# Will this change to a Trainium2 kernel pass its check?

The kernel runs 3 model parts in a row (siglip, confl, internlm) on the 8 cores of one Trainium2 chip. It is written with Tile and Bass and kept as a source tree under src/, which a build step joins into one file. The check builds it, runs it in the instruction-level simulator with the race detector on, and compares the outputs with a reference. The source before the change passes.

## The change

~~~diff
--- a/src/common/consts.py
+++ b/src/common/consts.py
@@ -1,6 +1,7 @@
 from concourse import mybir
 ALU = mybir.AluOpType
 AX = mybir.AxisListType
+EPS = (1e-06, 1e-05)
 def make(nc, a, s):
     p, v = nc.gpsimd, nc.vector
     ident, sel, gsum, selg, perm, fold = (a[n] for n in ("ident", "sel", "gsum", "selg", "perm", "fold"))
@@ -9,6 +10,10 @@
     p.affine_select(ident[:, :], ident[:, :], [[-1, 128]], ALU.is_equal, 0.0, base=0, channel_multiplier=1).then_inc(s.con_pool, 1)
     v.memset(sel[:, :, :], 0.0)
     v.memset(a["ones"][:, :], 1.0)
+    v.memset(a["ones1"][:, :], 1.0)
+    v.memset(a["eps"][:, :, 0:1], 0.0)
+    for i, eps in enumerate(EPS):
+        v.memset(a["eps"][:, i, 1:2], eps)
     v.wait_ge(s.con_pool, 1)
     v.drain()
     v.tensor_copy(a["ident32"][:, :], ident[:, :])
--- a/src/common/own.py
+++ b/src/common/own.py
@@ -1,7 +1,7 @@
 from concourse import mybir
 from src.common import exchange
 from src.common.exchange import ARRIVE
-from src.common.rsqrt import rsqrt
+from src.common.rsqrt import rsqrt1
 ALU = mybir.AluOpType
 BANK = 5
 BIAS = (0, 1, 4, 5, 6, 7)
@@ -13,13 +13,16 @@
     return (a["selh"], a["selgh"]) if k in DIRECT[h] and k in HALVED else (a["sel"], a["selg"])
 def stat(a, h):
     return a.bank[BANK + h][:, 500:502]
+def epsilon(nc, a, h, k, first):
+    return nc.tensor.matmul(stat(a, h), a["ones1"][:, :], a["eps"][:, int(k > 0), :], start=first, stop=False, skip_group_check=True)
 def seed(nc, a, s, h, k, W):
     t, ps, direct = nc.tensor, a.f32(BANK + h, W), k in DIRECT[h]
     t.wait_ge(s.own_dve[h], 2 * k + 2)
     t.wait_ge(s.own_act[h], sum(j < k for j in DIRECT[h]))
     if direct:
         t.matmul(ps, a["ident32"][:, :], a["xown"][:, h, 0:W], start=True, stop=False, skip_group_check=True)
-    t.matmul(ps, ones(a, h, k)[1][:, :], a["brow"][:, BIAS[k], 0:W], start=not direct, stop=False, skip_group_check=True)
+    epsilon(nc, a, h, k, not direct)
+    t.matmul(ps, ones(a, h, k)[1][:, :], a["brow"][:, BIAS[k], 0:W], start=False, stop=False, skip_group_check=True)
 def total(nc, a, s, h, k, W):
     t, ps, recv, sel = nc.tensor, a.f32(BANK + h, W), a[f"recv{h}"], ones(a, h, k)[0]
     for u in range(2):
@@ -46,17 +49,15 @@
     v.scalar_tensor_tensor(mv[:, 1:2], mv[:, 0:1], mv[:, 0:1], mv[:, 1:2], ALU.mult, ALU.add).then_inc(s.own_dve[h], 1)
 def average(nc, a, s, h, k):
     nc.tensor.wait_ge(s.own_dve[h], 2 * k + 3)
-    nc.tensor.matmul(stat(a, h), a["gsum"][:, :], a["mv"][:, h, :], start=True, stop=True, skip_group_check=True).then_inc(s.own_pe[h], 1)
-def moments(nc, a, s, h, k, eps):
+    nc.tensor.matmul(stat(a, h), a["gsum"][:, :], a["mv"][:, h, :], start=False, stop=True, skip_group_check=True).then_inc(s.own_pe[h], 1)
+def moments(nc, a, s, h, k):
     v, ps, tot = nc.vector, stat(a, h), a["tot"][:, h, :]
     v.wait_ge(s.own_pe[h], 2 * k + 3)
-    v.tensor_scalar(tot[:, 1:2], ps[:, 1:2], eps, None, ALU.add)
-    v.drain()
-    v.scalar_tensor_tensor(tot[:, 2:3], ps[:, 0:1], ps[:, 0:1], tot[:, 1:2], ALU.mult, ALU.subtract)
-    return ps[:, 0:1], rsqrt(v, tot[:, 2:3], a["nw"][:, h, :, 0:1])
-def normalize(nc, a, s, h, k, W, eps, gain, bias):
+    v.tensor_scalar(tot[:, 2:3], ps[:, 0:1], ps[:, 0:1], ps[:, 1:2], ALU.mult, ALU.subtract)
+    return ps[:, 0:1], rsqrt1(v, tot[:, 2:3], a["nw"][:, h, :])
+def normalize(nc, a, s, h, k, W, gain, bias):
     v, xn, tmp = nc.vector, a[f"xn{h}"][:, 0:W], a[f"tmp{h}"][:, 0:W]
-    mean, r = moments(nc, a, s, h, k, eps)
+    mean, r = moments(nc, a, s, h, k)
     v.scalar_tensor_tensor(tmp, place(a, h, k, W), mean, gain, ALU.subtract, ALU.mult)
     v.drain()
     v.scalar_tensor_tensor(xn, tmp, r, bias, ALU.mult, ALU.add)
--- a/src/common/plan.py
+++ b/src/common/plan.py
@@ -14,12 +14,13 @@
 def constants():
     yield chain(0, 2176, ("ident", BF, 128, 128), ("sel", BF, 128, 2, 32), ("gsum", F, 128, 128), ("selg", BF, 4, 128),
                 ("perm", BF, 128, 128), ("fold", F, 128, 32), ("ident32", F, 128, 128), ("junk", F, 128, 8), ("ones", F, 128, 1))
+    yield chain(208352, 208896, ("ones1", F, 1, 128), ("eps", F, 1, 2, 2))
     yield chain(2176, 11072, ("biasA", BF, 128, 9), ("gainA", F, 128, 9), ("vecS", F, 128, 64),
                 ("vecC", F, 128, 64), ("taps", F, 128, 17), ("brow", BF, 4, 8, 288), ("qkvb", F, 128, 6))
 def owner():
     both = lambda name, dtype, n: ((name + "0", dtype, 128, n), (name + "1", dtype, 128, n))
     yield chain(11072, 22528, ("xown", F, 128, 2, 288), *both("xn", BF, 288), *both("tmp", F, 288),
-                *both("hsend", BF, 288), ("st", F, 128, 2, 6), ("mv", F, 128, 2, 2), ("tot", F, 128, 2, 4), ("nw", F, 128, 2, 2, 4),
+                *both("hsend", BF, 288), ("st", F, 128, 2, 6), ("mv", F, 128, 2, 2), ("tot", F, 128, 2, 4), ("nw", F, 128, 2, 8),
                 *both("y0_", BF, 288), *both("y1_", BF, 256), ("y2", BF, 128, 256),
                 ("selh", BF, 128, 2, 32), ("selgh", BF, 4, 128))
 def exchange():
--- a/src/common/rsqrt.py
+++ b/src/common/rsqrt.py
@@ -1,19 +1,29 @@
 from concourse import mybir
+from concourse.dve_ops import TENSOR_TENSOR_REDUCE
 ALU = mybir.AluOpType
 I32 = mybir.dt.int32
 MAGIC, STEPS = 1593770737, (1.6214944486454441, 1.889883464723885)
+def guess(v, y, nx):
+    v.drain()
+    v.tensor_scalar(y.bitcast(I32), nx.bitcast(I32), -0.5, float(MAGIC - (1 << 30)), ALU.mult, ALU.add)
+def rsqrt1(v, nx, w):
+    y, p, t, u, r = (w[:, i : i + 1] for i in range(5))
+    guess(v, y, nx)
+    v.drain()
+    v.custom_op(TENSOR_TENSOR_REDUCE, out=p, in0=y, in1=y, s0=STEPS[0], s1=nx, accum_out=t)
+    v.drain()
+    v.custom_op(TENSOR_TENSOR_REDUCE, out=r, in0=t, in1=t, s0=STEPS[1], s1=p, accum_out=u)
+    v.drain()
+    v.tensor_scalar(r, y, t, u, ALU.mult, ALU.mult)
+    return r
 def rsqrt(v, nx, w):
     y, a = w[:, 0, :], w[:, 1, :]
-    v.drain()
-    v.tensor_scalar(y.bitcast(I32), nx.bitcast(I32), -0.5, float(MAGIC - (1 << 30)), ALU.mult, ALU.add)
+    guess(v, y, nx)
     for step in STEPS:
         v.drain()
-        if y.shape[1] == 1:
-            v.scalar_tensor_tensor(a, y, y, nx, ALU.mult, ALU.mult)
-        else:
-            v.tensor_tensor(a, y, y, ALU.mult)
-            v.drain()
-            v.tensor_tensor(a, a, nx, ALU.mult)
+        v.tensor_tensor(a, y, y, ALU.mult)
+        v.drain()
+        v.tensor_tensor(a, a, nx, ALU.mult)
         v.drain()
         v.scalar_tensor_tensor(y, a, step, y, ALU.add, ALU.mult)
     return y
--- a/src/confl/chain.py
+++ b/src/confl/chain.py
@@ -1,5 +1,5 @@
 from src.common import own
-from src.confl.config import EPS, W
+from src.confl.config import W
 MOVES = ((0, 0, 256, 0, 0), (1, 0, 32, 0, 256), (1, 32, 224, 1, 0), (2, 0, 64, 1, 224), (2, 64, 192, 2, 0), (3, 0, 96, 2, 192), (3, 96, 160, 3, 0))
 def collect(nc, a, s, h, k, factor, seeded=False):
     seeded or own.seed(nc, a, s, h, k, W)
@@ -14,8 +14,8 @@
     v.tensor_tensor(y[:, :], ps, x[:, 0:Ws], own.ALU.add).then_inc(s.y_dve, 1)
     t.wait_ge(s.y_dve, h + 1)
     for g, lo, n, src, first in MOVES:
-        i = t.matmul(ps[32 * g : 32 * g + 32, lo : lo + n], a["ident"][:, 32 * src : 32 * src + 32], y[:, first : first + n], start=True, stop=True, skip_group_check=True)
-    i.then_inc(s.hand_pe, 1)
+        t.matmul(ps[32 * g : 32 * g + 32, lo : lo + n], a["ident"][:, 32 * src : 32 * src + 32], y[:, first : first + n], start=True, stop=True, skip_group_check=True)
+    own.epsilon(nc, a, h, k, False).then_inc(s.hand_pe, 1)
     v.wait_ge(s.hand_pe, h + 1)
     v.tensor_copy(x[:, 0:W], ps[:, 0:W])
     v.drain()
@@ -24,10 +24,10 @@
     return a["normL"][:, 2 * n, :], a["normL"][:, 2 * n + 1, :]
 def settle(nc, a, s, h, k, n):
     own.average(nc, a, s, h, k)
-    own.normalize(nc, a, s, h, k, W, EPS, *norm(a, n))
+    own.normalize(nc, a, s, h, k, W, *norm(a, n))
 def final(nc, a, s, h, k):
     v, x, tmp, (gain, bias) = nc.vector, own.place(a, h, k, W), a[f"tmp{h}"][:, 0:W], norm(a, 4)
-    mean, r = own.moments(nc, a, s, h, k, EPS)
+    mean, r = own.moments(nc, a, s, h, k)
     v.scalar_tensor_tensor(tmp, x, mean, gain, own.ALU.subtract, own.ALU.mult)
     v.drain()
     v.scalar_tensor_tensor(a[f"y1_{h}"][:, :], tmp, r, bias, own.ALU.mult, own.ALU.add).then_inc(s.y_dve, 1)
--- a/src/internlm/spread.py
+++ b/src/internlm/spread.py
@@ -1,6 +1,6 @@
 from concourse import mybir
 from src.common import exchange
-from src.common.rsqrt import rsqrt
+from src.common.rsqrt import rsqrt1
 from src.internlm.config import EPS
 ALU = mybir.AluOpType
 BANK = 6
@@ -16,7 +16,7 @@
     v, tot, xn = nc.vector, a["tot"][:, 1, :], a["xn1"][:, 0:256]
     v.wait_ge(s.il_pe, 1)
     v.tensor_scalar(tot[:, 1:2], a.f32(BANK, 1), -1.0 / 256, -EPS, ALU.mult, ALU.add)
-    r = rsqrt(v, tot[:, 1:2], a["nw"][:, 1, :, 0:1])
+    r = rsqrt1(v, tot[:, 1:2], a["nw"][:, 1, :])
     v.drain()
     v.tensor_scalar(xn, a["y1_1"][:, :], r, None, ALU.mult)
     v.drain()
--- a/src/prologue.py
+++ b/src/prologue.py
@@ -29,8 +29,8 @@
 def weights(nc, a, s, stream, ins, rows):
     cplan.norm_rows(nc, s, ins, rows)
     nc.sync.wait_ge(s.gat[1], ARRIVE)
+    splan.load_rows(nc, a, s, stream, ins)
     splan.load_rest(nc, a, s, stream, ins)
-    splan.load_rows(nc, a, s, stream, ins)
     cplan.load(nc, a, stream, ins)
     cplan.norms(nc, a, s, rows)
 def later(nc, a, s, stream, ins):
--- a/src/schedule.py
+++ b/src/schedule.py
@@ -30,7 +30,6 @@
     warm(nc, a, 5, 4)
     schain.settle(nc, a, s, 0)
     own.launch(nc, a, s, 0, 0, 288)
-    cplan.load_gated(nc, a, s, ins, pid)
     schain.collect(nc, a, s, 1)
     warm(nc, a, 4, 4)
     schain.settle(nc, a, s, 1)
@@ -38,6 +37,7 @@
     warm(nc, a, 7, 4)
     up_bias = a["vecS"][:, vs.col["b_up"] : vs.col["b_up"] + 4], S("b_up_t")
     sff.up(nc, a, s, stream, 0, up_bias, {})
+    cplan.load_gated(nc, a, s, ins, pid)
     tables.loaded(nc, s, stream)
     tables.expand(nc, a, s, stream, a["taps"])
     cqkv.clear(nc, a, s)
--- a/src/siglip/attn.py
+++ b/src/siglip/attn.py
@@ -8,12 +8,10 @@
     mix = lambda hd, h: a["mixT"][0:DH, hd, h * 256 : h * 256 + 256]
     for sem in (s.qk_dve, s.qk_act, s.v_act, s.v_dve):
         nc.tensor.wait_ge(sem, 2)
-    for load in (plan.BO, plan.BD):
-        nc.tensor.wait_ge(*stream.at(load))
-    nc.vector.wait_ge(s.norm_in, 128)
     half0 = project(nc, a, s, stream, 0)
     attention.run(nc, a, s, 0, q, k, v, mix, lambda hd: a["qkvb"][0:DH, 4 + hd : 5 + hd], DH, 0, 5, {8: half0[0:3], 9: half0[3:6]})
     mlp.down(project(nc, a, s, stream, 1), {})
+    chain.loaded(nc, s, stream)
     chain.collect(nc, a, s, 0)
 def project(nc, a, s, stream, h):
     lhs = lambda m, u: a["mixT"][:, m, h * 256 + u * 128 : h * 256 + u * 128 + 128]
--- a/src/siglip/chain.py
+++ b/src/siglip/chain.py
@@ -1,10 +1,15 @@
 from src.common import own
-from src.siglip.config import EPS, W
+from src.siglip import plan
+from src.siglip.config import W
+def loaded(nc, s, stream):
+    for load in (plan.BO, plan.BD):
+        nc.tensor.wait_ge(*stream.at(load))
+    nc.vector.wait_ge(s.norm_in, 128)
 def collect(nc, a, s, h):
     own.seed(nc, a, s, h, 0, W)
     own.total(nc, a, s, h, 0, W)
     own.update(nc, a, s, h, 0, W)
 def settle(nc, a, s, h):
     own.average(nc, a, s, h, 0)
-    own.normalize(nc, a, s, h, 0, W, EPS, a["normS"][:, 0, :], a["normS"][:, 1, :])
+    own.normalize(nc, a, s, h, 0, W, a["normS"][:, 0, :], a["normS"][:, 1, :])
 
--- a/src/siglip/config.py
+++ b/src/siglip/config.py
@@ -1,5 +1,5 @@
 D, K, W = 1152, 9, 288
 DH, HEADS, QKV = 72, 2, 144
-SCALE, EPS = 0.11785113, 1e-06
+SCALE = 0.11785113
 FF = [128, 128, 128, 128, 26]
 
--- a/src/siglip/entry.py
+++ b/src/siglip/entry.py
@@ -1,6 +1,6 @@
 from concourse import bass, mybir
 from src.common import own
-from src.siglip.config import EPS, W
+from src.siglip.config import W
 ALU = mybir.AluOpType
 def load(nc, a, s, ins, pid):
     for t in range(4):
@@ -11,12 +11,13 @@
     nc.tensor.wait_ge(s.res_in[h], 32)
     for g in range(4):
         i = nc.tensor.matmul(a.f32(h, W)[32 * g : 32 * g + 32, :], a["ident"][r, r], a["x64"][r, W * g : W * g + W], start=True, stop=True, skip_group_check=True)
+    own.epsilon(nc, a, h, -1, True)
     i.then_inc(s.res_pe, 1)
     nc.vector.wait_ge(s.res_pe, h + 1)
     own.rows(nc, a, s, h, a.f32(h, W))
 def settle(nc, a, s, h):
     v = nc.vector
-    mean, r = own.moments(nc, a, s, h, -1, EPS)
+    mean, r = own.moments(nc, a, s, h, -1)
     v.drain()
     v.tensor_scalar(a[f"xn{h}"][:, :], a.f32(h, W), mean, r, ALU.subtract, ALU.mult)
     own.turn(nc, a, s, h, W)
~~~

## Review

The diff moves epsilon into PSUM columns 500:502 of bank 5 + h through own.epsilon and flips start flags in seed and average. Which lines of src/common/own.py set BANK, DIRECT, stat, rows, update and turn, and which instructions precede and follow the new matmul on that bank?

~~~text
$ cat -n src/common/own.py | sed -n '1,80p'
1	from concourse import mybir
2	from src.common import exchange
3	from src.common.exchange import ARRIVE
4	from src.common.rsqrt import rsqrt
5	ALU = mybir.AluOpType
6	BANK = 5
7	BIAS = (0, 1, 4, 5, 6, 7)
8	DIRECT = ((3, 4), (2, 3, 4, 5))
9	HALVED = (2, 5)
10	def place(a, h, k, W):
11	    return a.f32(BANK + h, W) if k in DIRECT[h] else a["xown"][:, h, 0:W]
12	def ones(a, h, k):
13	    return (a["selh"], a["selgh"]) if k in DIRECT[h] and k in HALVED else (a["sel"], a["selg"])
14	def stat(a, h):
15	    return a.bank[BANK + h][:, 500:502]
16	def seed(nc, a, s, h, k, W):
17	    t, ps, direct = nc.tensor, a.f32(BANK + h, W), k in DIRECT[h]
18	    t.wait_ge(s.own_dve[h], 2 * k + 2)
19	    t.wait_ge(s.own_act[h], sum(j < k for j in DIRECT[h]))
20	    if direct:
21	        t.matmul(ps, a["ident32"][:, :], a["xown"][:, h, 0:W], start=True, stop=False, skip_group_check=True)
22	    t.matmul(ps, ones(a, h, k)[1][:, :], a["brow"][:, BIAS[k], 0:W], start=not direct, stop=False, skip_group_check=True)
23	def total(nc, a, s, h, k, W):
24	    t, ps, recv, sel = nc.tensor, a.f32(BANK + h, W), a[f"recv{h}"], ones(a, h, k)[0]
25	    for u in range(2):
26	        t.wait_ge(s.sct[h][u], ARRIVE * (k + 1))
27	        for g in range(4):
28	            i = t.matmul(ps[32 * g : 32 * g + 32, :], sel[:, u, :], recv[:, u, g * W : g * W + W], start=False, stop=u == 1, skip_group_check=True)
29	    i.then_inc(s.own_pe[h], 1)
30	def add(nc, a, s, h, k, W, factor):
31	    v, x = nc.vector, a["xown"][:, h, 0:W]
32	    v.drain()
33	    v.wait_ge(s.own_pe[h], 2 * k + 2)
34	    if k not in DIRECT[h]:
35	        v.scalar_tensor_tensor(x, a.f32(BANK + h, W), factor, x, ALU.mult, ALU.add)
36	        v.drain()
37	def update(nc, a, s, h, k, W, factor=1.0):
38	    add(nc, a, s, h, k, W, factor)
39	    rows(nc, a, s, h, place(a, h, k, W))
40	def rows(nc, a, s, h, x):
41	    v, st, mv = nc.vector, a["st"][:, h, :], a["mv"][:, h, :]
42	    v.bn_stats(st, x)
43	    v.drain()
44	    v.bn_aggr(mv, st)
45	    v.drain()
46	    v.scalar_tensor_tensor(mv[:, 1:2], mv[:, 0:1], mv[:, 0:1], mv[:, 1:2], ALU.mult, ALU.add).then_inc(s.own_dve[h], 1)
47	def average(nc, a, s, h, k):
48	    nc.tensor.wait_ge(s.own_dve[h], 2 * k + 3)
49	    nc.tensor.matmul(stat(a, h), a["gsum"][:, :], a["mv"][:, h, :], start=True, stop=True, skip_group_check=True).then_inc(s.own_pe[h], 1)
50	def moments(nc, a, s, h, k, eps):
51	    v, ps, tot = nc.vector, stat(a, h), a["tot"][:, h, :]
52	    v.wait_ge(s.own_pe[h], 2 * k + 3)
53	    v.tensor_scalar(tot[:, 1:2], ps[:, 1:2], eps, None, ALU.add)
54	    v.drain()
55	    v.scalar_tensor_tensor(tot[:, 2:3], ps[:, 0:1], ps[:, 0:1], tot[:, 1:2], ALU.mult, ALU.subtract)
56	    return ps[:, 0:1], rsqrt(v, tot[:, 2:3], a["nw"][:, h, :, 0:1])
57	def normalize(nc, a, s, h, k, W, eps, gain, bias):
58	    v, xn, tmp = nc.vector, a[f"xn{h}"][:, 0:W], a[f"tmp{h}"][:, 0:W]
59	    mean, r = moments(nc, a, s, h, k, eps)
60	    v.scalar_tensor_tensor(tmp, place(a, h, k, W), mean, gain, ALU.subtract, ALU.mult)
61	    v.drain()
62	    v.scalar_tensor_tensor(xn, tmp, r, bias, ALU.mult, ALU.add)
63	    turn(nc, a, s, h, W)
64	def turn(nc, a, s, h, W):
65	    v, xn, K = nc.vector, a[f"xn{h}"][:, 0:W], W // 32
66	    v.drain()
67	    v.transpose(a[f"hsend{h}"][:, 0:W].rearrange("p (c t) -> p c t", c=K), xn.rearrange("p (q c) -> p c q", c=K)).then_inc(s.own_dve[h], 1)
68	def save(nc, a, s, h, k, W):
69	    nc.scalar.wait_ge(s.own_dve[h], 2 * k + 4)
70	    nc.scalar.copy(a["xown"][:, h, 0:W], place(a, h, k, W)).then_inc(s.own_act[h], 1)
71	def launch(nc, a, s, h, k, W, hold=True):
72	    nc.gpsimd.wait_ge(s.own_dve[h], 2 * k + 4)
73	    exchange.gather(nc, s, a[f"hall{h}"][:, :, 0:W], a[f"hsend{h}"][:, 0:W], s.gat[h])
74	    if hold:
75	        nc.gpsimd.wait_ge(s.gat[h], ARRIVE * (k + 2))
~~~

Lines 14 to 22 and 47 to 49 show that stat columns 500:502 share bank 5 + h with the 0:W sums, and average now depends on epsilon surviving. The diff moves cplan.load_gated in src/schedule.py near warm calls. Which bank do the warm calls hit between epsilon and average, and what stands before and after load_gated?

~~~text
$ cat -n src/schedule.py | sed -n '1,80p'
1	from concourse import mybir
2	from src import prologue
3	from src.common import outputs, own, plan, vectors
4	from src.common.arena import Arena
5	from src.common.sems import Sems
6	from src.common.stream import Stream
7	from src.common.warm import table, warm
8	from src.confl import attn, chain, conv, ff, tables
9	from src.confl import plan as cplan
10	from src.confl import qkv as cqkv
11	from src.internlm import keys, mix, scores, spread
12	from src.internlm import qkv as iqkv
13	from src.siglip import attn as sattn
14	from src.siglip import chain as schain
15	from src.siglip import ff as sff
16	from src.siglip import start
17	ACT = mybir.ActivationFunctionType
18	BF = mybir.dt.bfloat16
19	def blocks(nc, a, s, stream, ins, pid, vs, vc, vt, full):
20	    S, C = (lambda n: a["vecS"][:, vs.col[n] :]), (lambda n: a["vecC"][:, vc.col[n] :])
21	    C1 = lambda n: C(n)[:, 0:1]
22	    key = lambda c: keys.chunk(nc, a, s, stream, c, (4, 7))
23	    got = lambda h, k, factor, seeded=False: chain.collect(nc, a, s, h, k, factor, seeded)
24	    take = lambda h: chain.handover(nc, a, s, h, 1, 288)
25	    go = lambda h, k, n: chain.settle(nc, a, s, h, k, n)
26	    out = lambda h, k: own.launch(nc, a, s, h, k, 256)
27	    keep = lambda h, k: own.save(nc, a, s, h, k, 256)
28	    sattn.run(nc, a, s, stream)
29	    table(nc, a, ACT.Gelu_apprx_tanh, 0)
30	    warm(nc, a, 5, 4)
31	    schain.settle(nc, a, s, 0)
32	    own.launch(nc, a, s, 0, 0, 288)
33	    cplan.load_gated(nc, a, s, ins, pid)
34	    schain.collect(nc, a, s, 1)
35	    warm(nc, a, 4, 4)
36	    schain.settle(nc, a, s, 1)
37	    own.launch(nc, a, s, 1, 0, 288)
38	    warm(nc, a, 7, 4)
39	    up_bias = a["vecS"][:, vs.col["b_up"] : vs.col["b_up"] + 4], S("b_up_t")
40	    sff.up(nc, a, s, stream, 0, up_bias, {})
41	    tables.loaded(nc, s, stream)
42	    tables.expand(nc, a, s, stream, a["taps"])
43	    cqkv.clear(nc, a, s)
44	    sff.down(nc, a, s, stream, 0, {})
45	    sff.up(nc, a, s, stream, 1, up_bias, {3: lambda: take(0), 4: lambda: go(0, 1, 0)})
46	    sff.down(nc, a, s, stream, 1, {1: lambda: out(0, 1)})
47	    table(nc, a, ACT.Silu, 1)
48	    tables.turn(nc, a, s)
49	    warm(nc, a, 3, 4)
50	    up1 = lambda h, hooks: ff.up(nc, a, s, stream, h, "f1", 10 + 4 * h, 3, C("b_f1up"), cplan.F1UP, hooks)
51	    down1 = lambda h, hooks: ff.down(nc, a, s, stream, h, "f1", 10 + 4 * h, (24 + 4 * h, 16 + 4 * h, 8), cplan.F1DOWN, hooks)
52	    up1(0, {2: lambda: take(1), 3: lambda: go(1, 1, 0)})
53	    down1(0, {0: lambda: out(1, 1)})
54	    nc.tensor.wait_ge(s.tab_dve, 3)
55	    key(0)
56	    nc.tensor.wait_ge(s.up_act, 14)
57	    warm(nc, a, 4, 0)
58	    up1(1, {2: lambda: got(0, 2, 0.5), 3: lambda: go(0, 2, 1)})
59	    own.launch(nc, a, s, 0, 2, 256, False)
60	    down1(1, {})
61	    own.seed(nc, a, s, 1, 2, 256)
62	    nc.tensor.wait_ge(s.kt_act, 2)
63	    warm(nc, a, 5, 4)
64	    cqkv.project(nc, a, s, stream, 0, 4, (24, 8), C1, {0: lambda: got(1, 2, 0.5, True), 1: lambda: go(1, 2, 1)})
65	    out(1, 2)
66	    cqkv.rotate(nc, a, s, 0)
67	    warm(nc, a, 12, 5)
68	    cqkv.project(nc, a, s, stream, 1, 4, (24, 8), C1)
69	    table(nc, a, ACT.Exp, 2)
70	    cqkv.rotate(nc, a, s, 1)
71	    keep(1, 2)
72	    for h in range(2):
73	        outputs.send(nc, s, full[0], a[f"y0_{h}"][:, :], h, s.yout0)
74	    attn.run(nc, a, s, stream, 8, 4, (32, 24, 8), 3)
75	    table(nc, a, ACT.Sigmoid, 3)
76	    go(0, 3, 2)
77	    out(0, 3)
78	    key(1)
79	    keep(0, 3)
80	    got(1, 3, 1.0, True)
~~~

The diff adds the chain at 208352 to 208896 and reshapes nw, and its seed now relies on what a start flag does to the rest of a bank. Which lines in src set chains, arenas, banks and the warm helper, and which lines use nw, con_dve and load_rows?

~~~text
$ grep -rnE 'chain\([0-9]|def warm|\.bank\b|"nw"|load_gated|load_rows|load_rest|cplan\.load|con_dve|2[01][0-9]{4}|norm_in|def weights|prologue\.' src
src/prologue.py:22:    nc.tensor.wait_ge(s.con_dve, 1)
src/prologue.py:29:def weights(nc, a, s, stream, ins, rows):
src/prologue.py:32:    splan.load_rest(nc, a, s, stream, ins)
src/prologue.py:33:    splan.load_rows(nc, a, s, stream, ins)
src/prologue.py:34:    cplan.load(nc, a, stream, ins)
src/prologue.py:52:    cplan.load_last(nc, a, stream, ins, cplan.F2UP)
src/prologue.py:54:    cplan.load_last(nc, a, stream, ins, cplan.F2DOWN)
src/schedule.py:33:    cplan.load_gated(nc, a, s, ins, pid)
src/schedule.py:164:        pid = prologue.first(nc, a, s, stream, ins, vs, vc, vt)
src/schedule.py:165:        start.run(nc, a, s, stream, a["vecS"][:, vs.col["b_q"] :], lambda: prologue.columns(nc, a, s, vs, vt, vc))
src/schedule.py:166:        prologue.weights(nc, a, s, stream, ins, norms[:, :])
src/schedule.py:167:        prologue.later(nc, a, s, stream, ins)
src/internlm/spread.py:19:    r = rsqrt(v, tot[:, 1:2], a["nw"][:, 1, :, 0:1])
src/internlm/plan.py:20:def weights(nc, a, stream, ins, which):
src/internlm/scores.py:31:    return a.bank[1][:, 256:258]
src/internlm/qkv.py:29:            x = t.matmul(a.bank[bank][:, lo : lo + B], w, tokens.tile(a["hall1"], c, 1), start=c == 0, stop=c == K - 1)
src/common/warm.py:1:def warm(nc, a, n, bank):
src/common/arena.py:12:        self.bank = [nc.alloc_psum_tensor(f"bank{i}", [128, 512], F32) for i in range(BANKS)]
src/common/arena.py:21:        return [self.t[n][(slice(None),) * len(self.t[n].shape)] for n in names] + [self.bank[b][:, :] for b in banks]
src/common/arena.py:25:        return self.bank[i][:, 0:n]
src/common/arena.py:27:        return self.bank[i][:, :].bitcast(BF16)[:, 0:n]
src/common/consts.py:28:    v.tensor_scalar(a["selgh"][:, :], selg[:, :], 0.5, None, ALU.mult).then_inc(s.con_dve, 1)
src/common/plan.py:3:SLAB = 208896
src/common/plan.py:15:    yield chain(0, 2176, ("ident", BF, 128, 128), ("sel", BF, 128, 2, 32), ("gsum", F, 128, 128), ("selg", BF, 4, 128),
src/common/plan.py:17:    yield chain(2176, 11072, ("biasA", BF, 128, 9), ("gainA", F, 128, 9), ("vecS", F, 128, 64),
src/common/plan.py:21:    yield chain(11072, 22528, ("xown", F, 128, 2, 288), *both("xn", BF, 288), *both("tmp", F, 288),
src/common/plan.py:22:                *both("hsend", BF, 288), ("st", F, 128, 2, 6), ("mv", F, 128, 2, 2), ("tot", F, 128, 2, 4), ("nw", F, 128, 2, 2, 4),
src/common/plan.py:27:    yield chain(22528, 55296, *both("hall", 128, 8, 288), *both("part", 128, 2, 1152), *both("recv", 128, 2, 1152), *both("hid", 128, 5, 256))
src/common/plan.py:28:    yield chain(50176, 55296, ("y2all", BF, 128, 8, 256))
src/common/plan.py:29:    yield chain(31744, 40960, ("h1", BF, 128, 9, 512))
src/common/plan.py:30:    yield chain(50176, 55296, ("x64", BF, 64, 1152))
src/common/plan.py:32:    yield chain(55296, 67776, ("qT", BF, 128, 2, 512), ("kT", BF, 128, 2, 512), ("V", BF, 128, 4, 144), ("P", BF, 128, 3, 512),
src/common/plan.py:34:    yield chain(55296, 67776, ("rowS", BF, 1, 5632))
src/common/plan.py:35:    yield chain(67776, 86272, ("cs", BF, 128, 2, 4, 32), ("cexp", BF, 128, 8, 128), ("cosT", BF, 128, 512), ("sinT", BF, 128, 512),
src/common/plan.py:39:    yield chain(68288, 70336, ("inverse", BF, 128, 3, 128))
src/common/plan.py:40:    yield chain(67776, 86272, ("it1", F, 128, 256), ("it2", F, 128, 128), ("rot", F, 128, 128), ("prod", F, 128, 256), ("vT", BF, 128, 128),
src/common/plan.py:43:def weights():
src/common/plan.py:44:    yield chain(86272, 94464, ("normS", BF, 128, 2, 288), ("normL", BF, 128, 10, 256))
src/common/plan.py:45:    yield chain(94880, 128480, ("sw_qkv", BF, 128, 3, 9, 144), ("sw_o", BF, 128, 2, 1152), ("sw_up", BF, 128, 9, 538), ("sw_down", BF, 128, 5, 1152))
src/common/plan.py:46:    yield chain(94464, 102656, ("v0", BF, 128, 32, 128))
(62 lines in all)
~~~

Schedule lines 30 to 68 show warm arguments as count then bank, with line 67 the one on bank 5, and line 33 sits between launch and collect. The rest of the schedule decides whether anything stands between each seed and its average. In what order do keep, got, go, spread and warm run from line 81 on?

~~~text
$ cat -n src/schedule.py | sed -n '80,159p'
80	    got(1, 3, 1.0, True)
81	    go(1, 3, 2)
82	    out(1, 3)
83	    key(2)
84	    keep(1, 3)
85	    nc.tensor.wait_ge(s.dn_act, 28)
86	    nc.tensor.wait_ge(s.dn_dve, 12)
87	    warm(nc, a, 5, 2)
88	    conv.glu(nc, a, s, stream, 0, 5, C1)
89	    warm(nc, a, 4, 2)
90	    conv.glu(nc, a, s, stream, 1, 5, C1)
91	    table(nc, a, ACT.Silu, 4)
92	    nc.tensor.wait_ge(s.kt_act, 6)
93	    conv.taps(nc, a, s)
94	    iqkv.angles(nc, a)
95	    for c in (3, 4):
96	        keys.chunk(nc, a, s, stream, c, (2, 3))
97	    conv.norm(nc, a, s, C1)
98	    nc.tensor.wait_ge(s.kt_act, 10)
99	    for j, h in enumerate((1, 0)):
100	        conv.project(nc, a, s, stream, h, (40 + 4 * j, 28 + 2 * j, 12 + 2 * j), {})
101	        own.seed(nc, a, s, h, 4, 256)
102	    nc.tensor.wait_ge(s.cv_dve, 4)
103	    for h in (1, 0):
104	        got(h, 4, 1.0, True)
105	        go(h, 4, 3)
106	        out(h, 4)
107	        for c in (5, 6) if h else ():
108	            key(c)
109	        keep(h, 4)
110	    nc.tensor.wait_ge(s.dn_act, 32)
111	    nc.tensor.wait_ge(s.dn_dve, 16)
112	    warm(nc, a, 5, 2)
113	    up2 = lambda j, h, hooks: ff.up(nc, a, s, stream, h, "f2", 18 + 4 * j, 6, C("b_f2up"), cplan.F2UP, hooks)
114	    down2 = lambda j, h, hooks, later=None: ff.down(nc, a, s, stream, h, "f2", 18 + 4 * j, (48 + 4 * j, 32 + 4 * j, 16), cplan.F2DOWN, hooks, later)
115	    for t in range(2):
116	        iqkv.fold(nc, a, s, stream, C(f"ilm_g{t}"), t)
117	    up2(0, 1, {})
118	    down2(0, 1, {})
119	    own.seed(nc, a, s, 1, 5, 256)
120	    up2(1, 0, {3: lambda: got(1, 5, 0.5, True)})
121	    def last_norm():
122	        own.average(nc, a, s, 1, 5)
123	        chain.final(nc, a, s, 1, 5)
124	        spread.square(nc, a, s)
125	    def last_spread():
126	        spread.average(nc, a, s, 13)
127	        spread.normalize(nc, a, s)
128	    rest = []
129	    down2(1, 0, {0: last_norm, 2: last_spread}, rest)
130	    spread.launch(nc, a, s)
131	    nc.gpsimd.wait_ge(s.gat[1], 112)
132	    for send in rest:
133	        send()
134	    key(7)
135	    warm(nc, a, 20, 0)
136	def tail(nc, a, s, full):
137	    outputs.send(nc, s, full[2], a["y1_1"][:, :], 0, s.yout1)
138	    table(nc, a, ACT.Exp, 5)
139	    iqkv.project(nc, a, s, 7)
140	    iqkv.rotate(nc, a, s)
141	    scores.cached(nc, a, s, lambda: (own.seed(nc, a, s, 0, 5, 256), own.total(nc, a, s, 0, 5, 256)))
142	    scores.softmax(nc, a, s, lambda: own.add(nc, a, s, 0, 5, 256, 0.5))
143	    own.rows(nc, a, s, 0, own.place(a, 0, 5, 256))
144	    nc.sync.wait_ge(s.yout0, 16 * 8)
145	    nc.sync.wait_ge(s.il_pe, 8)
146	    nc.sync.nop().then_inc(s.fin, 1)
147	    nc.scalar.wait_ge(s.yout1, 16 * 4)
148	    nc.scalar.nop().then_inc(s.fin1, 1)
149	    own.average(nc, a, s, 0, 5)
150	    chain.final(nc, a, s, 0, 5)
151	def run(tc, ins, outs):
152	    nc = tc.nc
153	    ins = {n: t[(slice(None),) * len(t.shape)] for n, t in ins.items()}
154	    a = Arena(nc, plan.SLAB)
155	    for table in plan.tables():
156	        a.place(table)
157	    s, stream = Sems(tc), Stream(tc)
158	    vs, vc, vt = vectors.Vectors(), vectors.Vectors(), vectors.Vectors()
159	    rows = (outs[0], outs[1][0:256, :], outs[1][256:512, :])
~~~

The schedule shows go directly after got in lines 80 and 81 and in lines 104 and 105. The chain grep named arena.py for the banks. Which lines of src choose PSUM banks through f32, bf or BANK constants, and could any of them open a group in bank 5 or 6 inside a gap?

~~~text
$ grep -rnE 'a\.f32\(|a\.bf\(|a\.b16\(|a\.bank|BANK|def f32|start=True|warm\(|bank' src
src/prologue.py:23:    ps = a.f32(7, vs.w)
src/prologue.py:66:    ps = a.f32(7, vs.w)
src/prologue.py:71:        ps = a.f32((2, 4)[i], vec.w)
src/schedule.py:30:    warm(nc, a, 5, 4)
src/schedule.py:35:    warm(nc, a, 4, 4)
src/schedule.py:38:    warm(nc, a, 7, 4)
src/schedule.py:49:    warm(nc, a, 3, 4)
src/schedule.py:57:    warm(nc, a, 4, 0)
src/schedule.py:63:    warm(nc, a, 5, 4)
src/schedule.py:67:    warm(nc, a, 12, 5)
src/schedule.py:87:    warm(nc, a, 5, 2)
src/schedule.py:89:    warm(nc, a, 4, 2)
src/schedule.py:112:    warm(nc, a, 5, 2)
src/schedule.py:135:    warm(nc, a, 20, 0)
src/internlm/mix.py:6:    t, ps = nc.tensor, a.f32(7, 256)
src/internlm/mix.py:10:    t.matmul(ps, a["vN"][:, :], a["idiag"][:, :, :].rearrange("p g b -> p (g b)"), start=True, stop=False, skip_group_check=True)
src/internlm/mix.py:23:    for n, bank in enumerate((0, 1, 2, 3)):
src/internlm/mix.py:26:            x = t.matmul(a.f32(bank), a["mixI"][:, g * 128 : g * 128 + 128], a["iw_o"][:, g, cols], start=g == 0, stop=g == 1)
src/internlm/mix.py:30:        (eng.tensor_copy if n % 2 else eng.copy)(part[:, cols], a.f32(bank)).then_inc(sem, 1)
src/internlm/mix.py:39:    t, ps, recv, y2 = nc.tensor, a.f32(6, 256), flat(a["recv1"]), a["y2"]
src/internlm/mix.py:40:    t.matmul(ps, a["perm"][:, :], a["y1_1"][:, :], start=True, stop=False, skip_group_check=True)
src/internlm/spread.py:6:BANK = 6
src/internlm/spread.py:14:    nc.tensor.matmul(a.f32(BANK, 1), a["gsum"][:, :], a["mv"][:, 1, 0:1], start=True, stop=True).then_inc(s.il_pe, 1)
src/internlm/spread.py:18:    v.tensor_scalar(tot[:, 1:2], a.f32(BANK, 1), -1.0 / 256, -EPS, ALU.mult, ALU.add)
src/internlm/scores.py:8:    t, ps = nc.tensor, a.f32(2, 256)
src/internlm/scores.py:15:                x = t.matmul(fresh(a)[:, g : g + 1], a["prod"][:, g * B : g * B + B], a["ones"][:, 0:1], start=True, stop=True, skip_group_check=True)
src/internlm/scores.py:22:    t.transpose(a.b16(6, B), a["vT"][:, :], a["ident"][:, :]).then_inc(s.il_pe, 1)
src/internlm/scores.py:24:    nc.scalar.copy(a["vN"][:, :], a.b16(6, B)).then_inc(s.il_act, 1)
src/internlm/scores.py:27:        x = t.transpose(a.f32(3, 256)[:, g * 128 : g * 128 + 128], a["sT"][:, g * 128 : g * 128 + 128], a["ident32"][:, :])
src/internlm/scores.py:31:    return a.bank[1][:, 256:258]
src/internlm/scores.py:33:    v, sc = a.f32(3, 256).rearrange("p (g s) -> p g s", g=2), nc.scalar
src/internlm/scores.py:58:    pt = a.b16(4, 256)
src/internlm/qkv.py:26:    for m, (bank, lo) in enumerate(OUT):
src/internlm/qkv.py:29:            x = t.matmul(a.bank[bank][:, lo : lo + B], w, tokens.tile(a["hall1"], c, 1), start=c == 0, stop=c == K - 1)
src/internlm/qkv.py:32:    nc.scalar.copy(a["vT"][:, :], a.f32(7, B)).then_inc(s.il_act, 1)
src/internlm/qkv.py:46:    turn(nc, a, by_group(a.f32(0, 2 * B)), by_group(a["it1"][:, :]), q).then_inc(s.il_dve, 1)
src/internlm/qkv.py:48:    turn(nc, a, a.f32(1, B), a["it2"][:, 0:B], a["rot"][:, :])
src/internlm/keys.py:3:def chunk(nc, a, s, stream, c, banks):
src/internlm/keys.py:8:        ps, n = a.b16(banks[i]), 2 * c + i
src/internlm/keys.py:17:        src = a.b16(banks[i]).rearrange("p (r b q) -> p b q r", r=GROUP, b=plan.KB)
(99 lines in all)
~~~

The new epsilon matmul relies on what a start flag does to columns outside its own write in the same bank. No printed line says this yet. Where do the docs or the library describe the start flag, the pending zero region and accumulation in PSUM?

~~~text
$ grep -rnE 'zero.region|pending.zero|start=True|start_flag|has_written|accumulat.*bank|skip_group_check' docs
(library or docs, not printed)
~~~

Docs 02-psum.md lines 113 to 173, found by the grep, say a start flag clears written marks for the whole bank in each touched quadrant, silently when the check is skipped. The printed list stopped before common, confl and siglip. Hazards: bank 5 or 6 reused before average, slab end overlap, swapped loads, moved waits, moved load_gated. Which computed bank arguments exist?

~~~text
$ grep -rnE 'a\.(f32|b16)\([a-zA-Z(]|a\.bank\[[a-z]|[A-Z]*(BANK|OUT|UP|DN)S? = |bank\w* (=|in) |attention\.run|own\.(seed|average|total)|entry\.(rows|settle|sums|\w+)\(' src
src/prologue.py:9:    entry.load(nc, a, s, ins, pid)
src/prologue.py:71:        ps = a.f32((2, 4)[i], vec.w)
src/schedule.py:61:    own.seed(nc, a, s, 1, 2, 256)
src/schedule.py:101:        own.seed(nc, a, s, h, 4, 256)
src/schedule.py:119:    own.seed(nc, a, s, 1, 5, 256)
src/schedule.py:122:        own.average(nc, a, s, 1, 5)
src/schedule.py:141:    scores.cached(nc, a, s, lambda: (own.seed(nc, a, s, 0, 5, 256), own.total(nc, a, s, 0, 5, 256)))
src/schedule.py:149:    own.average(nc, a, s, 0, 5)
src/internlm/mix.py:23:    for n, bank in enumerate((0, 1, 2, 3)):
src/internlm/mix.py:26:            x = t.matmul(a.f32(bank), a["mixI"][:, g * 128 : g * 128 + 128], a["iw_o"][:, g, cols], start=g == 0, stop=g == 1)
src/internlm/mix.py:30:        (eng.tensor_copy if n % 2 else eng.copy)(part[:, cols], a.f32(bank)).then_inc(sem, 1)
src/internlm/spread.py:6:BANK = 6
src/internlm/spread.py:14:    nc.tensor.matmul(a.f32(BANK, 1), a["gsum"][:, :], a["mv"][:, 1, 0:1], start=True, stop=True).then_inc(s.il_pe, 1)
src/internlm/spread.py:18:    v.tensor_scalar(tot[:, 1:2], a.f32(BANK, 1), -1.0 / 256, -EPS, ALU.mult, ALU.add)
src/internlm/qkv.py:7:OUT = ((0, 0), (0, B), (1, 0), (7, 0))
src/internlm/qkv.py:29:            x = t.matmul(a.bank[bank][:, lo : lo + B], w, tokens.tile(a["hall1"], c, 1), start=c == 0, stop=c == K - 1)
src/internlm/keys.py:2:GROUP = 8
src/internlm/keys.py:8:        ps, n = a.b16(banks[i]), 2 * c + i
src/internlm/keys.py:17:        src = a.b16(banks[i]).rearrange("p (r b q) -> p b q r", r=GROUP, b=plan.KB)
src/common/warm.py:4:        nc.tensor.matmul(a.f32(bank), a["ident"][:, :], zeros, start=True, stop=True, skip_group_check=True)
src/common/arena.py:5:BANKS = 8
src/common/arena.py:12:        self.bank = [nc.alloc_psum_tensor(f"bank{i}", [128, 512], F32) for i in range(BANKS)]
src/common/mlp.py:10:        ps = a.f32((n + m) % 2, 256)
src/common/own.py:6:BANK = 5
src/common/own.py:11:    return a.f32(BANK + h, W) if k in DIRECT[h] else a["xown"][:, h, 0:W]
src/common/own.py:17:    t, ps, direct = nc.tensor, a.f32(BANK + h, W), k in DIRECT[h]
src/common/own.py:24:    t, ps, recv, sel = nc.tensor, a.f32(BANK + h, W), a[f"recv{h}"], ones(a, h, k)[0]
src/common/own.py:35:        v.scalar_tensor_tensor(x, a.f32(BANK + h, W), factor, x, ALU.mult, ALU.add)
src/common/attention.py:12:    nc.tensor.matmul(a.f32(SCORES[i % 3]), q(i % 2, i // 2), k(i % 2), start=True, stop=True).then_inc(s.at_s, 1)
src/common/attention.py:15:    nc.vector.tensor_reduce(a["sm"][:, i % 4, 0:1], a.f32(SCORES[i % 3]), AX.X, ALU.max, negate=True).then_inc(s.at_m, 1)
src/common/attention.py:21:    nc.scalar.activation(a["P"][:, i % 3, :], a.f32(SCORES[i % 3]), ACT.Exp, bias=sm[:, 0:1], accum_out=sm[:, 1:2]).then_inc(s.at_e, 1)
src/confl/chain.py:5:    seeded or own.seed(nc, a, s, h, k, W)
src/confl/chain.py:6:    own.total(nc, a, s, h, k, W)
src/confl/chain.py:9:    v, t, x, y, ps = nc.vector, nc.tensor, a["xown"][:, h, :], a[f"y0_{h}"], a.f32(own.BANK + h, Ws)
src/confl/chain.py:10:    own.seed(nc, a, s, h, k, Ws)
src/confl/chain.py:11:    own.total(nc, a, s, h, k, Ws)
src/confl/chain.py:26:    own.average(nc, a, s, h, k)
src/confl/attn.py:15:    attention.run(nc, a, s, n, q, k, v, mix, lambda hd: 0.0, DH, 64, 5, {0: [rest], 8: half0[0:2], 9: half0[2:4]})
src/confl/attn.py:18:        own.seed(nc, a, s, h, k0, W)
src/confl/conv.py:18:            x = t.matmul(a.f32(GLU[h][i], 256), w[:, i, c, :], tokens.half(hall, c), start=c == 0, stop=c == K - 1)
(70 lines in all)
~~~

The listing shows confl and common bank arguments, with mlp.py line 10 using banks 0 and 1, but was cut before siglip, so the entry gap remains open there. The diff places ones1 and eps at 208352, just below SLAB 208896 of plan.py line 3. Which chains reach past 208352?

~~~text
$ cat -n src/common/plan.py | sed -n '1,80p'
1	from concourse import mybir
2	BF, F = mybir.dt.bfloat16, mybir.dt.float32
3	SLAB = 208896
4	def chain(o, end, *items):
5	    out = {}
6	    for name, dtype, *shape in items:
7	        n = 4 if dtype == F else 2
8	        for s in shape[1:]:
9	            n *= s
10	        out[name] = (o, shape, dtype)
11	        o += -(-n // 32) * 32
12	    assert o <= end, (items[0][0], o, end)
13	    return out
14	def constants():
15	    yield chain(0, 2176, ("ident", BF, 128, 128), ("sel", BF, 128, 2, 32), ("gsum", F, 128, 128), ("selg", BF, 4, 128),
16	                ("perm", BF, 128, 128), ("fold", F, 128, 32), ("ident32", F, 128, 128), ("junk", F, 128, 8), ("ones", F, 128, 1))
17	    yield chain(2176, 11072, ("biasA", BF, 128, 9), ("gainA", F, 128, 9), ("vecS", F, 128, 64),
18	                ("vecC", F, 128, 64), ("taps", F, 128, 17), ("brow", BF, 4, 8, 288), ("qkvb", F, 128, 6))
19	def owner():
20	    both = lambda name, dtype, n: ((name + "0", dtype, 128, n), (name + "1", dtype, 128, n))
21	    yield chain(11072, 22528, ("xown", F, 128, 2, 288), *both("xn", BF, 288), *both("tmp", F, 288),
22	                *both("hsend", BF, 288), ("st", F, 128, 2, 6), ("mv", F, 128, 2, 2), ("tot", F, 128, 2, 4), ("nw", F, 128, 2, 2, 4),
23	                *both("y0_", BF, 288), *both("y1_", BF, 256), ("y2", BF, 128, 256),
24	                ("selh", BF, 128, 2, 32), ("selgh", BF, 4, 128))
25	def exchange():
26	    both = lambda name, *shape: ((name + "0", BF, *shape), (name + "1", BF, *shape))
27	    yield chain(22528, 55296, *both("hall", 128, 8, 288), *both("part", 128, 2, 1152), *both("recv", 128, 2, 1152), *both("hid", 128, 5, 256))
28	    yield chain(50176, 55296, ("y2all", BF, 128, 8, 256))
29	    yield chain(31744, 40960, ("h1", BF, 128, 9, 512))
30	    yield chain(50176, 55296, ("x64", BF, 64, 1152))
31	def scratch():
32	    yield chain(55296, 67776, ("qT", BF, 128, 2, 512), ("kT", BF, 128, 2, 512), ("V", BF, 128, 4, 144), ("P", BF, 128, 3, 512),
33	                ("PT", BF, 128, 2, 512), ("mixT", BF, 128, 2, 512), ("sm", F, 128, 4, 4))
34	    yield chain(55296, 67776, ("rowS", BF, 1, 5632))
35	    yield chain(67776, 86272, ("cs", BF, 128, 2, 4, 32), ("cexp", BF, 128, 8, 128), ("cosT", BF, 128, 512), ("sinT", BF, 128, 512),
36	                ("swap", BF, 128, 128), ("diag", BF, 128, 15, 128), ("uT", BF, 128, 526), ("qraw", BF, 128, 512), ("kraw", BF, 128, 512),
37	                ("vraw", BF, 128, 2, 256), ("rt", F, 128, 2, 256), ("sig", F, 128, 2, 256), ("cst", F, 128, 4, 6), ("cmv", F, 128, 4, 2),
38	                ("csq", F, 128, 2, 4), ("ctot", F, 128, 2, 4), ("cstall", F, 128, 8, 8), ("cn", BF, 128, 4, 128))
39	    yield chain(68288, 70336, ("inverse", BF, 128, 3, 128))
40	    yield chain(67776, 86272, ("it1", F, 128, 256), ("it2", F, 128, 128), ("rot", F, 128, 128), ("prod", F, 128, 256), ("vT", BF, 128, 128),
41	                ("vN", BF, 128, 128), ("qI", BF, 128, 128, 2), ("sT", F, 128, 256), ("im", F, 128, 4), ("isum", F, 128, 8),
42	                ("iP", F, 128, 2, 128), ("iPb", BF, 128, 2, 128), ("idiag", BF, 128, 2, 128), ("iPT", BF, 128, 128, 2), ("mixI", BF, 128, 256))
43	def weights():
44	    yield chain(86272, 94464, ("normS", BF, 128, 2, 288), ("normL", BF, 128, 10, 256))
45	    yield chain(94880, 128480, ("sw_qkv", BF, 128, 3, 9, 144), ("sw_o", BF, 128, 2, 1152), ("sw_up", BF, 128, 9, 538), ("sw_down", BF, 128, 5, 1152))
46	    yield chain(94464, 102656, ("v0", BF, 128, 32, 128))
47	    yield chain(102656, 110848, ("v1", BF, 128, 32, 128))
48	    yield chain(112096, 128480, ("v2", BF, 128, 32, 128), ("v3", BF, 128, 32, 128))
49	    yield chain(128480, 175584, ("cw_f1up", BF, 128, 8, 512), ("cw_f1down", BF, 128, 4, 1024), ("cw_qkv", BF, 128, 3, 8, 128), ("cw_o", BF, 128, 1, 1024),
50	                ("cw_pw1", BF, 128, 2, 8, 128), ("cw_pw2", BF, 128, 1, 1024), ("cw_f2up", BF, 128, 8, 512), ("cw_f2down", BF, 128, 4, 1024))
51	    yield chain(128480, 144864, ("iw_qkv", BF, 128, 16, 512))
52	    yield chain(144864, 153056, ("iw_o", BF, 128, 2, 2048))
53	    yield chain(175584, SLAB, ("kTc", BF, 128, 128, 128))
54	    yield chain(191968, 208352, ("rowT", BF, 1, 2048), ("sg_qkv", BF, 128, 3, 9, 144))
55	    yield chain(175584, 191968, ("rowC", BF, 1, 4096))
56	def tables():
57	    for part in (constants, owner, exchange, scratch, weights):
58	        yield from part()
~~~

Lines 53 and 3 of plan.py answer it: kTc needs 128 x 128 x 2 = 32768 bytes from 175584, so ends at 208352, and no printed chain covers 208352 to 208896; that hazard closes. The diff also swaps load_rows and load_rest and delays waits on plan.BO and plan.BD. What do these loads write, count and wait for?

~~~text
$ cat -n src/siglip/plan.py | sed -n '1,75p'
1	from src.common.vectors import spread
2	from src.siglip.config import DH
3	WQ, WK, WV, BO, BD, UP, DOWN, DOWN_T, WO = range(9)
4	FIRST = 2
5	def vectors(vec, ins):
6	    g = lambda n: ins[f"siglip_{n}"]
7	    for n in ("b_a", "g_a"):
8	        vec.add(n, g(n), 9)
9	    for n in ("b_q", "b_k", "b_v"):
10	        vec.add(n, g(n), 1, 2)
11	    vec.add("b_up", g("b_up")[0:512], 4)
12	    vec.add("b_up_t", g("b_up")[512:538])
13	def rows(w, k):
14	    return w.rearrange("(p c) n -> p c n", c=k)
15	def load(nc, a, stream, ins):
16	    g = lambda n: ins[f"siglip_{n}"]
17	    for i, n in enumerate(("w_q", "w_k", "w_v")):
18	        stream.load(nc.scalar, WQ + i, a["sw_qkv"][:, i, :, :], rows(g(n), 9))
19	def load_rows(nc, a, s, stream, ins):
20	    g = lambda n: ins[f"siglip_{n}"]
21	    for i, n in ((BO, "b_o"), (BD, "b_down")):
22	        stream.load(nc.sync, i, a["brow"][:, i - BO, :], g(n).rearrange("(g w) -> g w", g=4))
23	    for i, n in enumerate(("g_m", "b_m")):
24	        spread(nc.sync, a["normS"][:, i, :], g(n), s.norm_in)
25	def load_rest(nc, a, s, stream, ins):
26	    g = lambda n: ins[f"siglip_{n}"]
27	    put = lambda i, out, in_: stream.load(nc.sync, i, out, in_)
28	    put(UP, a["sw_up"][:, :, :], rows(g("w_up"), 9))
29	    put(DOWN, a["sw_down"][:, 0:4, :], rows(g("w_down")[0:512, :], 4))
30	    put(DOWN_T, a["sw_down"][0:26, 4, :], g("w_down")[512:538, :])
31	    nc.sync.wait_ge(s.zero, 1)
32	    put(WO, a["sw_o"][0:DH, :, :], g("w_o").rearrange("(h p) n -> p h n", p=DH))
~~~

siglip/plan.py lines 19 to 32 show load_rows writing brow and normS on sync, while load_rest has the zero wait before the sw_o load; stream counts are still unread. The swap and the later attn.py wait make two count hazards. Which lines define Stream.at and its semaphores, and which lines increment or wait on norm_in and zero, or define load_gated?

~~~text
$ grep -rnE 'norm_in|s\.zero|load_gated|gated|def (at|spread)|self\.(s|sem|sems|n|q|order|seen|count|issued|done)\b|class Stream|i % |TENSOR_TENSOR_REDUCE|row_in' src
src/schedule.py:33:    cplan.load_gated(nc, a, s, ins, pid)
src/common/stream.py:2:class Stream:
src/common/stream.py:5:    def at(self, key):
src/common/stream.py:7:        return self.ring[i % RING], 16 * (i // RING + 1)
src/common/stream.py:12:            eng.wait_ge(self.ring[i % RING], 16 * (i // RING))
src/common/stream.py:13:        eng.dma_start(out=out, in_=in_).then_inc(self.ring[i % RING], 16)
src/common/vectors.py:3:        self.n, self.w, self.col, self.loads, self.cuts = 0, 0, {}, [], []
src/common/vectors.py:7:        self.loads.append((self.n, n, ap))
src/common/vectors.py:11:                self.cuts += [(self.w, self.n + b * m + c, m // k, k, p) for p in starts]
src/common/vectors.py:13:        self.n += n
src/common/vectors.py:28:def spread(eng, out, ap, sem):
src/common/attention.py:12:    nc.tensor.matmul(a.f32(SCORES[i % 3]), q(i % 2, i // 2), k(i % 2), start=True, stop=True).then_inc(s.at_s, 1)
src/common/attention.py:15:    nc.vector.tensor_reduce(a["sm"][:, i % 4, 0:1], a.f32(SCORES[i % 3]), AX.X, ALU.max, negate=True).then_inc(s.at_m, 1)
src/common/attention.py:17:    sm = a["sm"][:, i % 4, :]
src/common/attention.py:21:    nc.scalar.activation(a["P"][:, i % 3, :], a.f32(SCORES[i % 3]), ACT.Exp, bias=sm[:, 0:1], accum_out=sm[:, 1:2]).then_inc(s.at_e, 1)
src/common/attention.py:23:    sm, last = a["sm"][:, i % 4, :], i == COMBOS - 1
src/common/attention.py:34:    eng.tensor_scalar(a["inverse"][:, i % 3, :], a["ident"][:, :], sm[:, 2:3], None, ALU.mult).then_inc(s.at_p, 1)
src/common/attention.py:36:    t, P, ps = nc.tensor, a["P"][:, i % 3, :], a.f32(5 + i % 2)
src/common/attention.py:41:        x = t.matmul(ps[:, c * 128 : c * 128 + 128], P[:, c * 128 : c * 128 + 128], a["inverse"][:, i % 3, :], start=True, stop=True, skip_group_check=True)
src/common/attention.py:47:    nc.scalar.copy(a["PT"][:, i % 2, :], a.f32(5 + i % 2)).then_inc(s.at_c, 1)
src/common/attention.py:49:    lo, col = rows * (i % 2), 0 if rows or i // 4 else 256 * (i % 2)
src/common/attention.py:50:    return a.bank[PV[i // 4][i % 2]][lo : lo + dh, col : col + 256]
src/common/attention.py:56:        x = nc.tensor.matmul(po, v(c, i % 2), a["PT"][:, i % 2, c * 128 : c * 128 + 128], start=c == 0, stop=c == 3, skip_group_check=True)
src/common/attention.py:60:    nc.vector.tensor_scalar(mix(i % 2, i // 4), region(a, i, dh, rows), bias(i % 2), None, ALU.add).then_inc(s.at_x, 1)
src/common/sems.py:5:rot_act tab_pe tab_dve norm_in row_in glu_pe glu_act glu_dve cv_pe cv_dve cv_tr
src/common/sems.py:6:cv_act sent norm_in2 kt_pe kt_act il_pe il_dve il_act il_sq fold_dve il_fold
src/confl/tables.py:35:    nc.vector.wait_ge(s.norm_in2, 64)
src/confl/plan.py:35:def load_gated(nc, a, s, ins, pid):
src/confl/plan.py:42:            nc.sync.dma_start(out=rows[2 * i + j, :], in_=ins["confl_" + ("g_", "b_")[j] + n]).then_inc(s.row_in, 16)
src/confl/plan.py:44:    nc.sync.wait_ge(s.row_in, 160)
src/confl/plan.py:47:        nc.sync.dma_start(out=a["normL"][32 * g : 32 * g + 32, :, :], in_=src).then_inc(s.norm_in2, 16)
src/siglip/attn.py:13:    nc.vector.wait_ge(s.norm_in, 128)
src/siglip/plan.py:24:        spread(nc.sync, a["normS"][:, i, :], g(n), s.norm_in)
src/siglip/plan.py:31:    nc.sync.wait_ge(s.zero, 1)
src/siglip/qkv.py:12:    x.then_inc(s.zero, 1)
src/siglip/qkv.py:51:        eng.wait_ge(s.zero, 1)
~~~

stream.py lines 5 to 13 show a ring with counts per load, and the grep over src shows norm_in incremented by siglip/plan.py line 24 with the wait in attn.py line 13; its spread loop was not shown. Of load_gated that grep shows the def line, 35 of src/confl/plan.py. In siglip, does project wait for WO, and what uses bank 5 or 6 between entry and average?

~~~text
$ grep -rnE 'stream\.at\(|a\.f32\(|a\.bank|a\.b16\(|entry\.|own\.|mlp\.|wait_ge\(s\.(con|res|norm|own)|BANK|OUT = |DN|qkv\.\w+\(|bank' src/siglip
src/siglip/ff.py:9:    mlp.up(nc, a, s, h, 5 * h, K, w, FF, ACT.Gelu_apprx_tanh, lambda m: bias[0][:, m : m + 1] if m < 4 else bias[1][:, 0:1], 2, stream.at(plan.UP), hooks)
src/siglip/ff.py:13:    nc.tensor.wait_ge(*stream.at(plan.DOWN_T))
src/siglip/ff.py:14:    mlp.down(mlp.steps(nc, a, s, h, (12 + 6 * h, 4 + 6 * h, 8), D, lhs, FF, a["sw_down"], ready, stream.at(plan.DOWN)), hooks)
src/siglip/chain.py:4:    own.seed(nc, a, s, h, 0, W)
src/siglip/chain.py:5:    own.total(nc, a, s, h, 0, W)
src/siglip/chain.py:6:    own.update(nc, a, s, h, 0, W)
src/siglip/chain.py:8:    own.average(nc, a, s, h, 0)
src/siglip/chain.py:9:    own.normalize(nc, a, s, h, 0, W, EPS, a["normS"][:, 0, :], a["normS"][:, 1, :])
src/siglip/start.py:7:        entry.statistics(nc, a, s, h)
src/siglip/start.py:9:        own.average(nc, a, s, h, -1)
src/siglip/start.py:11:        entry.settle(nc, a, s, h)
src/siglip/start.py:12:        own.launch(nc, a, s, h, -1, W, h == 0)
src/siglip/start.py:13:        qkv.scale(nc, a, s, stream, 2 * h)
src/siglip/start.py:14:    qkv.clear(nc, a, s)
src/siglip/start.py:15:    qkv.scale_k(nc, a, s, stream)
src/siglip/start.py:17:        qkv.fold(nc, a, s, stream, part)
src/siglip/start.py:19:    entry.residual(nc, a)
src/siglip/start.py:20:    qkv.biases(nc, a, s, cols)
src/siglip/start.py:23:        qkv.keys(nc, a, s, h)
src/siglip/start.py:24:        qkv.order(nc, a, s, h)
src/siglip/start.py:25:    qkv.keep(nc, a, s)
src/siglip/start.py:26:    qkv.values(nc, a, s)
src/siglip/attn.py:12:        nc.tensor.wait_ge(*stream.at(load))
src/siglip/attn.py:13:    nc.vector.wait_ge(s.norm_in, 128)
src/siglip/attn.py:16:    mlp.down(project(nc, a, s, stream, 1), {})
src/siglip/attn.py:21:    return mlp.steps(nc, a, s, h, (6 * h, 2 * h, 4 * h), D, lhs, [128, 128], a["sw_o"], ready, stream.at(plan.WO), (1, 2, 4, 5))
src/siglip/qkv.py:8:BANKS = (4, 7, 5, 6)
src/siglip/qkv.py:15:    t, w, ps, bias = nc.tensor, a["sw_qkv"], a.f32(FOLD, 6), a["biasA"]
src/siglip/qkv.py:17:    t.wait_ge(*stream.at(plan.WQ + part))
src/siglip/qkv.py:24:    nc.vector.wait_ge(*stream.at(plan.WQ + i))
src/siglip/qkv.py:29:    nc.scalar.wait_ge(*stream.at(plan.WK))
src/siglip/qkv.py:35:    nc.vector.tensor_tensor(a["qkvb"][0:DH, :], a.f32(FOLD, 6)[0:DH, :], cols[0:DH, 0:6], ALU.add).then_inc(s.fold_dve, 1)
src/siglip/qkv.py:43:            t.wait_ge(s.own_dve[1], 2)
src/siglip/qkv.py:44:        ps = a.f32(BANKS[g])[0:DH, h * 256 : h * 256 + 256]
src/siglip/qkv.py:54:        ps, b = a.f32(BANKS[g])[0:DH, :], a["qkvb"][0:DH, g : g + 1]
src/siglip/qkv.py:73:        ps = a.f32((u + 2) % 4, QKV)
src/siglip/entry.py:11:    nc.tensor.wait_ge(s.res_in[h], 32)
src/siglip/entry.py:13:        i = nc.tensor.matmul(a.f32(h, W)[32 * g : 32 * g + 32, :], a["ident"][r, r], a["x64"][r, W * g : W * g + W], start=True, stop=True, skip_group_check=True)
src/siglip/entry.py:15:    nc.vector.wait_ge(s.res_pe, h + 1)
src/siglip/entry.py:16:    own.rows(nc, a, s, h, a.f32(h, W))
(44 lines in all)
~~~

attn.py line 21 passes stream.at(plan.WO) to the projection, and the siglip lines show no con_dve wait before entry's matmuls, although start.py lines 7 and 9 put statistics before average. Epsilon there reads ones1 and eps, which DVE writes, so it needs such a wait. Does prologue.py line 22 run on the tensor engine before start.run?

~~~text
$ cat -n src/prologue.py | sed -n '1,72p'
1	from src.common import consts, exchange, vectors
2	from src.common.exchange import ARRIVE
3	from src.confl import plan as cplan
4	from src.internlm import plan as iplan
5	from src.siglip import entry, qkv
6	from src.siglip import plan as splan
7	def first(nc, a, s, stream, ins, vs, vc, vt):
8	    pid = nc.scalar.partition_id()
9	    entry.load(nc, a, s, ins, pid)
10	    splan.vectors(vs, ins)
11	    vectors.load(nc.sync, vs, a["rowS"], s.vec_in, slice(splan.FIRST))
12	    splan.load(nc, a, stream, ins)
13	    consts.make(nc, a, s)
14	    exchange.prepare(nc, s)
15	    cplan.vectors(vc, vt, ins)
16	    iplan.vectors(vc, vt, ins)
17	    cplan.vectors_pid(vc, ins, pid)
18	    vectors.load(nc.sync, vs, a["rowS"], s.vec_in1, slice(splan.FIRST, None))
19	    vectors.load(nc.sync, vt, a["rowT"], s.vec_in3)
20	    vectors.load(nc.sync, vc, a["rowC"], s.vec_in2, slice(-cplan.PIDS))
21	    vectors.load(nc.scalar, vc, a["rowC"], s.vec_in2, slice(-cplan.PIDS, None))
22	    nc.tensor.wait_ge(s.con_dve, 1)
23	    ps = a.f32(7, vs.w)
24	    vectors.columns(nc, a, vs, a["rowS"], ps, (s.vec_in, 16 * splan.FIRST), s.vec_pe, slice(0, 18))
25	    nc.vector.wait_ge(s.vec_pe, 1)
26	    nc.vector.tensor_copy(a["biasA"][:, :], ps[:, 0:9])
27	    nc.vector.tensor_copy(a["gainA"][:, :], ps[:, 9:18]).then_inc(s.col_dve, 1)
28	    return pid
29	def weights(nc, a, s, stream, ins, rows):
30	    cplan.norm_rows(nc, s, ins, rows)
31	    nc.sync.wait_ge(s.gat[1], ARRIVE)
32	    splan.load_rest(nc, a, s, stream, ins)
33	    splan.load_rows(nc, a, s, stream, ins)
34	    cplan.load(nc, a, stream, ins)
35	    cplan.norms(nc, a, s, rows)
36	def later(nc, a, s, stream, ins):
37	    wait = lambda sem, n: nc.sync.wait_ge(sem, ARRIVE * n)
38	    nc.sync.wait_ge(s.vec_pe, 4)
39	    wait(s.gat[1], 2)
40	    iplan.keys(nc, a, stream, ins, range(1))
41	    wait(s.sct[0][1], 2)
42	    iplan.keys(nc, a, stream, ins, range(1, 4))
43	    wait(s.sct[1][1], 2)
44	    iplan.values(nc, a, stream, ins, 0, 2)
45	    wait(s.sct[0][1], 3)
46	    iplan.keys(nc, a, stream, ins, range(4, 6))
47	    wait(s.sct[1][1], 3)
48	    iplan.values(nc, a, stream, ins, 2, 3)
49	    iplan.keys(nc, a, stream, ins, range(6, 7))
50	    wait(s.gat[1], 4)
51	    iplan.values(nc, a, stream, ins, 4, 6)
52	    cplan.load_last(nc, a, stream, ins, cplan.F2UP)
53	    wait(s.sct[1][1], 4)
54	    cplan.load_last(nc, a, stream, ins, cplan.F2DOWN)
55	    wait(s.gat[1], 5)
56	    iplan.weights(nc, a, stream, ins, range(1))
57	    iplan.keys(nc, a, stream, ins, range(7, 8))
58	    wait(s.conv, 1)
59	    iplan.weights(nc, a, stream, ins, range(1, 3))
60	    wait(s.sct[1][1], 5)
61	    iplan.last(nc, a, stream, ins)
62	    wait(s.sct[1][1], 6)
63	    iplan.values(nc, a, stream, ins, 3, 4)
64	    iplan.values(nc, a, stream, ins, 6, 8)
65	def columns(nc, a, s, vs, vt, vc):
66	    ps = a.f32(7, vs.w)
67	    nc.tensor.wait_ge(s.col_dve, 1)
68	    vectors.columns(nc, a, vs, a["rowS"], ps, (s.vec_in1, 16 * (len(vs.loads) - splan.FIRST)), s.vec_pe, slice(18, None))
69	    vectors.keep(nc, ps, a["vecS"][:, 0 : vs.w], (s.vec_pe, 2), s.vec_dve)
70	    for i, (vec, row, sem, out) in enumerate(((vt, "rowT", s.vec_in3, "taps"), (vc, "rowC", s.vec_in2, "vecC"))):
71	        ps = a.f32((2, 4)[i], vec.w)
72	        vectors.columns(nc, a, vec, a[row], ps, (sem, 16 * len(vec.loads)), s.vec_pe)
~~~

The read answers yes: prologue.py line 22 puts the tensor wait on con_dve inside first, which schedule.py lines 164 and 165 run before start.run. load_gated's body, spread's loop and TENSOR_TENSOR_REDUCE stay unread, so those three points stay open; no read line contradicts them. What result does the check of the changed kernel give?

## Verdict

1. The change adds epsilon through a matmul into stat columns 500:502, makes average accumulate, adds a short rsqrt, and moves loads and waits.
2. Heaviest risk: stale or cleared stat columns. Old average used start=True. Now entry and non-direct seeds start with epsilon; direct seeds start with ident32 over 128 partitions. The bank-wide clear makes epsilon overwrite; the later bias overwrites the old sums in non-direct seeds and accumulates onto the ident32 result in direct ones. Handover's MOVES clear all four quadrants again, but epsilon follows them. Warm line 67 on bank 5 follows go(0, 2, 1); warm lines 30 and 35 use bank 4; mlp.up uses banks 0 and 1. For owner 0, k=5, the printed scores and mix lines name no bank 5.
3. Overwriting a mean still being read: seed waits own_dve 2k+2, reached by the previous turn.
4. Epsilon reads DVE constants: the con_dve wait, prologue.py line 22, precedes start.run.
5. Memory: kTc ends at 175584 + 32768 = 208352, where ones1 begins; nw keeps 64 bytes.
6. Loads: Stream.at follows the ring; load_rows targets brow and normS. Project receives the WO wait. BO, BD and norm_in waits still precede collect and settle.
7. Open: load_gated's body, spread's count, and TENSOR_TENSOR_REDUCE's definition. Each is likely sound, since load_gated moves later but before tables.loaded, and the algebra fits product times s1 with sum plus s0.

Forecast: passes.

## The check

~~~text
tile_stack_siglip_confl_internlm.py: 41 modules, 1512 lines
Relative error of output 0 in the simulator: 3.650e-03
Relative error of output 1 in the simulator: 4.978e-03
Relative error of output 2 in the simulator: 6.475e-03
1 passed
~~~

## What the pass rests on

The check passed with errors of 3.650e-03, 4.978e-03 and 6.475e-03 for outputs 0, 1 and 2. The choice that carries most is the start flag of epsilon in seed, now the opener of the bank for non-direct sums. Does the check fail when that flag alone is always False?

In seed, epsilon with start=not direct clears the written marks of the whole bank 5 + h for non-direct k, so that it overwrites the old stat columns and the later bias matmul, now start=False, overwrites the old sums. With start=False always, marks left by earlier matmuls in that bank stay set. Where those marks cover the sum columns, the bias and the received partial sums then add onto stale data, and for h=0 at k=2 and k=5 add puts the stale part into xown. No wait changes, and skip_group_check keeps the group check silent, so the kernel should fail on its outputs.

~~~diff
--- a/src/common/own.py
+++ b/src/common/own.py
@@ -21,7 +21,7 @@
     t.wait_ge(s.own_act[h], sum(j < k for j in DIRECT[h]))
     if direct:
         t.matmul(ps, a["ident32"][:, :], a["xown"][:, h, 0:W], start=True, stop=False, skip_group_check=True)
-    epsilon(nc, a, h, k, not direct)
+    epsilon(nc, a, h, k, False)
     t.matmul(ps, ones(a, h, k)[1][:, :], a["brow"][:, BIAS[k], 0:W], start=False, stop=False, skip_group_check=True)
 def total(nc, a, s, h, k, W):
     t, ps, recv, sel = nc.tensor, a.f32(BANK + h, W), a[f"recv{h}"], ones(a, h, k)[0]
~~~

Wrong values: the build and the run should finish without a race or deadlock report, and the comparison with the reference should fail with relative errors far above the passing ones, likely in all three outputs.

~~~text
tile_stack_siglip_confl_internlm.py: 41 modules, 1512 lines
Relative error of output 0 in the simulator: 3.487e-01
Relative error of output 1 in the simulator: 3.588e-01
Relative error of output 2 in the simulator: 3.468e-01
E   AssertionError: relative error 3.487496e-01 > 2e-2 in output 0
E   assert 0.34874959845875375 < 0.02
1 failed
~~~

## Why

In the changed src/common/own.py, seed's first matmul into bank 5 + h carries start=True: ident32 for k in DIRECT[h], epsilon otherwise. By 02-psum.md, on trn2 that flag clears the written marks, not the data, of the whole bank in the 32-partition quadrants written; a later start=False matmul overwrites where marks are clear and adds where they are set. So epsilon overwrites columns 500:502, average adds onto it, and for non-direct k the bias overwrites old sums. With epsilon's flag always False in seed, the check failed on values, with errors of 3.487e-01, 3.588e-01 and 3.468e-01. That run does not separate stale sums from stale statistics, nor test the moved waits or loads. In both versions that passed, seed's first matmul carried start=True; where it was False for non-direct k, values failed.

Read before the verdict: src/common/own.py:1-80, src/schedule.py:1-80, src/schedule.py:80-159, src/common/plan.py:1-80, src/siglip/plan.py:1-75, src/prologue.py:1-72.
